# Will this change to a Trainium2 kernel pass its check?

The kernel runs 3 model parts in a row (sana, mpt1b, qwenmoe) on the 8 cores of one Trainium2 chip. It is written with Tile and Bass and kept as a source tree under src/, which a build step joins into one file. The check builds it, runs it in the instruction-level simulator with the race detector on, and compares the outputs with a reference. The source before the change passes.

## The change

~~~diff
--- a/src/common/stream.py
+++ b/src/common/stream.py
@@ -18,4 +18,17 @@
             sp.wait_ge(k.full[after % 4], after // 4 + 1)
         for slot_part, source in parts(k.buf[name]):
             sp.dma_start(out=slot_part, in_=source).then_inc(filled(k, name), 16)
+def trickle(k, loads):
+    sp = k.nc.sync
+    for name, _, _, parts, after in loads:
+        if after is not None:
+            sp.wait_ge(k.full[after % 4], after // 4 + 1)
+        for n, (slot_part, source) in enumerate(parts(k.buf[name])):
+            sem = filled(k, name + ".odd" if n % 2 else name)
+            if n >= 2:
+                sp.wait_ge(sem, 16 * (n // 2))
+            sp.dma_start(out=slot_part, in_=source).then_inc(sem, 16)
+def wait_trickled(k, engine, name, parts):
+    for n, half in enumerate((name, name + ".odd")):
+        engine.wait_ge(filled(k, half), 16 * ((parts + 1 - n) // 2))
 
--- a/src/mpt1b/config.py
+++ b/src/mpt1b/config.py
@@ -8,7 +8,7 @@
 QK, V, SCORE, ATTEND, OUT = (28, 30, 36), (29, 33, 39), (31, 37, 42), (34, 40, 45), (44, 47, 48)
 UP = ((49, 50), (55, 56), (60, 61))
 DOWN = ((51, 52, 53, 54), (58, 62, 64, 65), (66, 67, 68, 69))
-UP_PARTS, DOWN_PARTS = 4, (4, 4, 4, 4)
+FIRST_PARTS, UP_PARTS, DOWN_PARTS = 8, 4, (4, 4, 4, 4)
 LN_IN, PROBS, F_MID, F_UP = 28, 37, (43, 44, 45), ((46, 47), (50, 53), (60, 61))
 TURN, REDUCE, SIDE_END = 5, 9, 13
 G_A, G_M = 57, 73
--- a/src/mpt1b/ln_mid.py
+++ b/src/mpt1b/ln_mid.py
@@ -1,11 +1,11 @@
 from src.common import ln_cols
 from src.common.exchange import arrival, gather_rows
-from src.common.stream import filled
-from src.mpt1b.config import COLS, DIM, F_MID, G_M
+from src.common.stream import wait_trickled
+from src.mpt1b.config import COLS, DIM, F_MID, FIRST_PARTS, G_M
 from src.sana.config import TILES as TILES0
 NORM = ln_cols.ColumnNorm("mmid", TILES0, 2, 5, COLS, DIM, F_MID, (128, 128), G_M)
 def share_means(k):
-    k.nc.vector.wait_ge(filled(k, "m.wo"), 16)
+    wait_trickled(k, k.nc.vector, "m.wo", FIRST_PARTS)
     ln_cols.share_means(k, NORM, "m.wo")
 def put_means(k):
     ln_cols.put_means(k, NORM, "m.wo")
--- a/src/mpt1b/plan.py
+++ b/src/mpt1b/plan.py
@@ -1,6 +1,6 @@
 from src.common.kit import BF, F32, P
 from src.common.stream import NARROW, narrow
-from src.mpt1b.config import CHUNKS, COLS, DIM, DOWN_PARTS, MID, UP_PARTS, QK, TILES, V
+from src.mpt1b.config import CHUNKS, COLS, DIM, DOWN_PARTS, FIRST_PARTS, MID, UP_PARTS, QK, TILES, V
 from src.sana import config as sana
 CORE = ("core_a", "core_b", "hbm")
 SHARDS = {
@@ -54,8 +54,9 @@
 }
 def out_rows(k, i):
     return k.buf[f"m.h2T{i}"][:].rearrange("p c f -> p (c f)").rearrange("p (r c) -> p r c", r=8)
-def _chunks(source):
-    return lambda slot: [(slot[:, :, 0 : source.shape[1]], source.rearrange("(c p) n -> p c n", p=P))]
+def _chunks(source, n):
+    rows, width, each = source.rearrange("(c p) n -> p c n", p=P), source.shape[1], CHUNKS // n
+    return lambda slot: [(slot[:, each * j : each * (j + 1), 0:width], rows[:, each * j : each * (j + 1), :]) for j in range(n)]
 def _pieces(source, n):
     width = source.shape[1] // n
     rows = source.rearrange("(c p) n -> p c n", p=P)
@@ -63,7 +64,7 @@
 def loads(k):
     i, square, more, w = k.ins, (CHUNKS, COLS), (CHUNKS, COLS + 2), k.ins["mpt1b_w_up"]
     places = {"v": (10, None), "q": (0, sana.KV + 6), "k": (1, sana.KV + 7), "o": (11, None)}
-    first = [(f"m.w{n}", narrow(j), more if n == "o" else square, _chunks(i[f"mpt1b_w_{n}"][:, :]), after) for n, (j, after) in places.items()]
+    first = [(f"m.w{n}", narrow(j), more if n == "o" else square, _chunks(i[f"mpt1b_w_{n}"][:, :], FIRST_PARTS), after) for n, (j, after) in places.items()]
     free = (sana.QUERY + 3, sana.OUT + 3, sana.OUT + 3, sana.UP + 3)
     up = [(f"m.up{j}", narrow(2 + j), (4, MID), _pieces(w[512 * j : 512 * (j + 1), :], UP_PARTS), free[j]) for j in range(4)]
     w = i["mpt1b_w_down"]
--- a/src/mpt1b/qkv.py
+++ b/src/mpt1b/qkv.py
@@ -2,8 +2,8 @@
 from src.common.arena import SIDE
 from src.common.kit import BF, P
 from src.common.pe import chain, flip
-from src.common.stream import filled
-from src.mpt1b.config import CHUNKS, COLS, QK, TURN, V
+from src.common.stream import wait_trickled
+from src.mpt1b.config import CHUNKS, COLS, FIRST_PARTS, QK, TURN, V
 from src.mpt1b.ln_in import NORM
 def keys(k, i):
     nc, b, n = k.nc, k.buf, QK[i]
@@ -24,7 +24,7 @@
     nc.vector.tensor_copy(k.buf["m.v"][:, i, :], k.bank[n % 4][:, 0:COLS]).then_inc(k.free[n % 4], 1)
 def _product(k, i, n, cols, name):
     if i == 0:
-        k.nc.tensor.wait_ge(filled(k, name), 16)
+        wait_trickled(k, k.nc.tensor, name, FIRST_PARTS)
     pairs = [(k.buf["m.h"][:, i, c, :], k.buf[name][:, c, :]) for c in range(CHUNKS)]
     return chain(k.nc, k.bank[n % 4][:, cols], pairs)
 def turn(k, i):
--- a/src/sana/order.py
+++ b/src/sana/order.py
@@ -27,7 +27,8 @@
     stream.issue(k, loads[2:3])
     out.load(k)
     out.add_bias(k)
-    stream.issue(k, loads[3:])
+    stream.issue(k, loads[3:6])
+    stream.trickle(k, loads[6:])
 def attention(k):
     acts.use(k, acts.LOG_EXP)
     state.clear(k)
~~~

## Review

The change adds trickle and wait_trickled to src/common/stream.py and cuts the four first mpt1b weight loads into eight parts on two semaphores. This read is to show how filled, issue and narrow are defined in the present stream.py.

~~~text
$ cat -n src/common/stream.py | sed -n '1,40p'
1	from src.common.arena import start_of
2	from src.common.kit import BF, P
3	WIDE, NARROW = 10_368, 8_192
4	TAIL = 12 * NARROW + 64
5	def wide(j):
6	    return ("ring", WIDE * j)
7	def narrow(j):
8	    return ("ring", NARROW * j)
9	def place_loads(k, loads):
10	    for name, (region, offset), shape, _, _ in loads:
11	        k.buf[name] = k.nc.alloc_sbuf_tensor_at(name, [P, *shape], BF, offset=start_of(region) + offset)
12	def filled(k, name):
13	    return k.sem(f"filled.{name}")
14	def issue(k, loads):
15	    sp = k.nc.sync
16	    for name, _, _, parts, after in loads:
17	        if after is not None:
18	            sp.wait_ge(k.full[after % 4], after // 4 + 1)
19	        for slot_part, source in parts(k.buf[name]):
20	            sp.dma_start(out=slot_part, in_=source).then_inc(filled(k, name), 16)
~~~

The stream.py lines showed filled as a named semaphore from k.sem, narrow as ring offset 8192*j, and issue as one inc of 16 per part on sync. This grep asks where src/ waits on filled or issues loads.

~~~text
$ grep -rnE 'filled|issue\(|_chunks\(|stream\.|order\.load' src
src/mpt1b/down.py:5:from src.common.stream import filled
src/mpt1b/down.py:13:            nc.tensor.wait_ge(filled(k, f"m.down{j}"), 16 * DOWN_PARTS[j])
src/mpt1b/ln_mid.py:3:from src.common.stream import filled
src/mpt1b/ln_mid.py:8:    k.nc.vector.wait_ge(filled(k, "m.wo"), 16)
src/mpt1b/plan.py:57:def _chunks(source):
src/mpt1b/plan.py:66:    first = [(f"m.w{n}", narrow(j), more if n == "o" else square, _chunks(i[f"mpt1b_w_{n}"][:, :]), after) for n, (j, after) in places.items()]
src/mpt1b/up.py:4:from src.common.stream import filled
src/mpt1b/up.py:14:            nc.tensor.wait_ge(filled(k, f"m.up{j}"), 16 * UP_PARTS)
src/mpt1b/qkv.py:5:from src.common.stream import filled
src/mpt1b/qkv.py:27:        k.nc.tensor.wait_ge(filled(k, name), 16)
src/qwenmoe/project.py:3:from src.common.stream import filled
src/qwenmoe/project.py:23:        nc.tensor.wait_ge(filled(k, "q.w" + name), 16)
src/qwenmoe/plan.py:54:def _chunks(source):
src/qwenmoe/plan.py:66:    first = [(f"q.w{n}", at, square, _chunks(i[f"qwenmoe_w_{n}"][:, :]), after) for n, (at, after) in places.items()]
src/qwenmoe/plan.py:68:    last = [("q.wo", narrow(10), square, _chunks(i["qwenmoe_w_o"][:, :]), PROJECT)]
src/qwenmoe/attend.py:4:from src.common.stream import filled
src/qwenmoe/attend.py:84:        nc.tensor.wait_ge(filled(k, f"q.V{j}"), 16)
src/qwenmoe/out.py:4:from src.common.stream import filled
src/qwenmoe/out.py:9:    nc.tensor.wait_ge(filled(k, "q.wo"), 16)
src/qwenmoe/keys.py:3:from src.common.stream import filled
src/qwenmoe/keys.py:10:    nc.tensor.wait_ge(filled(k, slot), 16)
src/sana/ln_mid.py:4:from src.common.stream import filled
src/sana/ln_mid.py:11:    k.nc.vector.wait_ge(filled(k, "sana.wo"), 16 * OUT_PARTS)
src/sana/order.py:9:    plan.clear_chunks(k)
src/sana/order.py:16:    stream.issue(k, loads[0:1])
src/sana/order.py:18:    stream.issue(k, loads[1:2])
src/sana/order.py:20:    k.nc.gpsimd.wait_ge(stream.filled(k, "sana.wv"), 16 * plan.HEAD_PARTS)
src/sana/order.py:27:    stream.issue(k, loads[2:3])
src/sana/order.py:30:    stream.issue(k, loads[3:])
src/sana/project.py:5:from src.common.stream import filled
src/sana/project.py:28:            k.nc.tensor.wait_ge(filled(k, weight), 16 * HEAD_PARTS)
src/sana/plan.py:70:def clear_chunks(k):
src/sana/dense.py:3:from src.common.stream import filled
src/sana/dense.py:9:    nc.tensor.wait_ge(filled(k, weight), 16 * parts)
src/sana/up.py:6:from src.common.stream import filled
src/sana/up.py:16:    nc.tensor.wait_ge(filled(k, "sana.wup"), 16 * COL_PARTS)
src/schedule.py:39:        stream.place_loads(k, [*first, *m_first, *q_keys, *m_ups, *m_downs, *q_first, *q_last])
src/schedule.py:47:            stream.issue(k, [*m_ups, *m_downs])
src/schedule.py:51:            stream.issue(k, [q_keys[0], *q_first[:2]])
src/schedule.py:53:            stream.issue(k, [*q_first[2:], q_keys[1]])
(45 lines in all)
~~~

This grep asks where m.wv, m.wq, m.wk and m.wo are named in src/, to find each reader.

~~~text
$ grep -rnE 'm\.w[vqko]\b|m\.w\{|"m\.w|FIRST_PARTS|CHUNKS, COLS' src
src/mpt1b/ln_mid.py:8:    k.nc.vector.wait_ge(filled(k, "m.wo"), 16)
src/mpt1b/ln_mid.py:9:    ln_cols.share_means(k, NORM, "m.wo")
src/mpt1b/ln_mid.py:11:    ln_cols.put_means(k, NORM, "m.wo")
src/mpt1b/plan.py:3:from src.mpt1b.config import CHUNKS, COLS, DIM, DOWN_PARTS, MID, UP_PARTS, QK, TILES, V
src/mpt1b/plan.py:64:    i, square, more, w = k.ins, (CHUNKS, COLS), (CHUNKS, COLS + 2), k.ins["mpt1b_w_up"]
src/mpt1b/plan.py:66:    first = [(f"m.w{n}", narrow(j), more if n == "o" else square, _chunks(i[f"mpt1b_w_{n}"][:, :]), after) for n, (j, after) in places.items()]
src/mpt1b/qkv.py:6:from src.mpt1b.config import CHUNKS, COLS, QK, TURN, V
src/mpt1b/qkv.py:12:    for g, name in enumerate(("m.wq", "m.wk")):
src/mpt1b/qkv.py:22:    _product(k, i, n, slice(0, COLS), "m.wv").then_inc(k.full[n % 4], 1)
src/mpt1b/out.py:5:from src.mpt1b.config import CHUNKS, COLS, OUT
src/mpt1b/out.py:14:    chain(nc, acc, [(b["m.mixT"][:, i, c, :], b["m.wo"][:, c, :]) for c in range(CHUNKS)]).then_inc(k.full[n % 4], 1)
src/qwenmoe/project.py:5:from src.qwenmoe.config import ANGLE_PARTS, BIAS_PARTS, CHUNKS, COLS, GROUP, PROJECT, QK_ROWS, QKV_ROWS, RMS, ROWS, V_ROWS
src/qwenmoe/plan.py:4:from src.qwenmoe.config import CHUNKS, COLS, EXTRA, GROUP, PAIRS, PAST, PROJECT, QK_ROWS, QKV_ROWS, ROWS, TOKENS
src/qwenmoe/plan.py:63:    i, square = k.ins, (CHUNKS, COLS)
src/qwenmoe/out.py:5:from src.qwenmoe.config import CHUNKS, COLS, OUT, TOKENS
src/sana/plan.py:4:from src.sana.config import BROW, CHUNKS, COLS, DIM, HEAD_COLS, ONES, REPEATED, TILES
src/sana/plan.py:106:    heads, cols, more = (CHUNKS, HEAD_COLS), (CHUNKS, COLS), (CHUNKS, COLS + 2)
src/sana/dense.py:4:from src.sana.config import BROW_PARTS, CHUNKS, COLS
src/sana/up.py:7:from src.sana.config import B_M, B_UP, BIAS, BLOCKS, BROW_PARTS, CHUNKS, COLS, F_UP, UP
~~~

The greps gave qkv.py:27 and ln_mid.py:8 as waits on the four first loads, and out.py:14 as another reader of m.wo. This read asks what order src/schedule.py gives to first, m_first and later sync work.

~~~text
$ cat -n src/schedule.py | sed -n '1,80p'
1	from contextlib import ExitStack
2	from src.common import acts, consts, exchange, pe, stream
3	from src.common.arena import open_arena, place
4	from src.common.kit import Kit, P
5	from src.common.pool import PoolQueue
6	from src.common.section import finish, section
7	from src.mpt1b import alibi
8	from src.mpt1b import down as m_down
9	from src.mpt1b import ln_in as m_ln_in
10	from src.mpt1b import ln_mid as m_ln_mid
11	from src.mpt1b import order as mpt1b
12	from src.mpt1b import plan as m_plan
13	from src.mpt1b import up as m_up
14	from src.qwenmoe import attend as q_attend
15	from src.qwenmoe import keys
16	from src.qwenmoe import out as q_out
17	from src.qwenmoe import plan as q_plan
18	from src.qwenmoe import project as q_project
19	from src.qwenmoe import rows as q_rows
20	from src.qwenmoe import tables
21	from src.sana import order as sana
22	from src.sana import plan
23	from src.sana.config import ROWS
24	def store_rows(k, out, t, rows):
25	    k.nc.sync.dma_start(out=k.outs[out][t * P : (t + 1) * P, :], in_=rows.rearrange("p r c -> p (r c)"))
26	def run(tc, ins, outs):
27	    with ExitStack() as stack:
28	        k = Kit(tc, ins, outs)
29	        k.pool = PoolQueue(k.nc)
30	        open_arena(stack, k)
31	        consts.tables(k)
32	        alibi.table(k)
33	        tables.table(k)
34	        for buffers in (consts.BUFFERS, plan.BUFFERS, m_plan.BUFFERS, m_plan.MLP_BUFFERS, q_plan.EARLY_BUFFERS, q_plan.BUFFERS):
35	            place(k, buffers)
36	        first = plan.loads(k)
37	        m_first, m_ups, m_downs = m_plan.loads(k)
38	        q_keys, q_first, q_last = q_plan.loads(k)
39	        stream.place_loads(k, [*first, *m_first, *q_keys, *m_ups, *m_downs, *q_first, *q_last])
40	        with section(k, "rows"):
41	            sana.load(k, [*first, *m_first])
42	            sana.attention(k)
43	            sana.mlp(k)
44	            for i in range(3):
45	                m_ln_in.keep_residual(k, i)
46	            exchange.wait(k, k.nc.sync, "y0", 1)
47	            stream.issue(k, [*m_ups, *m_downs])
48	            mpt1b.attention(k)
49	            mpt_mlp(k)
50	            m_up.wait_input(k, k.nc.sync)
51	            stream.issue(k, [q_keys[0], *q_first[:2]])
52	            q_rows.wait_parts(k, k.nc.sync)
53	            stream.issue(k, [*q_first[2:], q_keys[1]])
54	        with tc.If(k.core == 0):
55	            for t in range(4):
56	                store_rows(k, 0, ROWS[t], plan.out_rows(k, t))
57	        with section(k, "tokens"):
58	            qwen_attention(k, q_last)
59	            last_rows(k)
60	        with tc.If(k.core == 0):
61	            for i in range(3):
62	                store_rows(k, 1, i, m_plan.out_rows(k, i))
63	            k.nc.sync.dma_start(out=outs[2][:, :], in_=q_plan.out_rows(k).rearrange("t r c -> t (r c)"))
64	def mpt_mlp(k):
65	    acts.use(k, acts.GELU)
66	    m_ln_mid.root(k, 0)
67	    m_up.step(k, 0, 0)
68	    m_ln_mid.turn(k, 2)
69	    m_ln_mid.share(k, 2)
70	    m_ln_mid.root(k, 1)
71	    m_up.step(k, 0, 1)
72	    m_up.turn(k, 0, 0)
73	    m_up.turn(k, 0, 1)
74	    m_ln_mid.root(k, 2)
75	    for c in range(4):
76	        m_down.step(k, 0, c)
77	    q_rows.send_parts(k)
78	    q_project.load(k)
79	    q_attend.clear(k)
80	    m_up.step(k, 1, 0)
~~~

The same greps put the q, k, v wait in src/mpt1b/qkv.py. This read asks at which i the wait is issued, where the reads of m.wq, m.wk and m.wv lie, and which engine holds the wait.

~~~text
$ cat -n src/mpt1b/qkv.py | sed -n '1,60p'
1	from src.common import ln_rows
2	from src.common.arena import SIDE
3	from src.common.kit import BF, P
4	from src.common.pe import chain, flip
5	from src.common.stream import filled
6	from src.mpt1b.config import CHUNKS, COLS, QK, TURN, V
7	from src.mpt1b.ln_in import NORM
8	def keys(k, i):
9	    nc, b, n = k.nc, k.buf, QK[i]
10	    ln_rows.wait_turned(k, NORM, i)
11	    nc.tensor.wait_ge(k.free[n % 4], n // 4)
12	    for g, name in enumerate(("m.wq", "m.wk")):
13	        last = _product(k, i, n, slice(COLS * g, COLS * (g + 1)), name)
14	    last.then_inc(k.full[n % 4], 1)
15	    if i >= 2:
16	        nc.scalar.wait_ge(k.full[SIDE], TURN + i - 1)
17	    nc.scalar.wait_ge(k.full[n % 4], n // 4 + 1)
18	    nc.scalar.copy(b["m.qk"][:, i % 2, :], k.bank[n % 4][:, :]).then_inc(k.free[n % 4], 1)
19	def values(k, i):
20	    nc, n = k.nc, V[i]
21	    nc.tensor.wait_ge(k.free[n % 4], n // 4)
22	    _product(k, i, n, slice(0, COLS), "m.wv").then_inc(k.full[n % 4], 1)
23	    nc.vector.wait_ge(k.full[n % 4], n // 4 + 1)
24	    nc.vector.tensor_copy(k.buf["m.v"][:, i, :], k.bank[n % 4][:, 0:COLS]).then_inc(k.free[n % 4], 1)
25	def _product(k, i, n, cols, name):
26	    if i == 0:
27	        k.nc.tensor.wait_ge(filled(k, name), 16)
28	    pairs = [(k.buf["m.h"][:, i, c, :], k.buf[name][:, c, :]) for c in range(CHUNKS)]
29	    return chain(k.nc, k.bank[n % 4][:, cols], pairs)
30	def turn(k, i):
31	    nc, b = k.nc, k.buf
32	    n = QK[i]
33	    nc.tensor.wait_ge(k.free[n % 4], n // 4 + 1)
34	    nc.tensor.wait_ge(k.free[SIDE], TURN + i)
35	    bank = k.bank[SIDE][:].bitcast(BF)
36	    flip(nc, bank, [b["m.qk"][:, i % 2, P * g : P * (g + 1)] for g in range(4)], b["ident"]).then_inc(k.full[SIDE], 1)
37	    nc.vector.wait_ge(k.full[SIDE], TURN + i + 1)
38	    out = b["m.qkT"][:, :, P * i : P * (i + 1)]
39	    nc.vector.tensor_copy(out, bank[:, 0:512].rearrange("p (g f) -> p g f", g=4)).then_inc(k.free[SIDE], 1)
~~~

The grep named src/sana/plan.py:106 as the shape line of its loads. This read asks how many loads Sana has, so that the cut at index 6 in order.py can be placed.

~~~text
$ cat -n src/sana/plan.py | sed -n '66,140p'
66	        rows = source[0:2176, cols].rearrange("(k p) c -> p k c", p=P)
67	        last = [(slot[0:ONES, 17, :], source[2176:DIM, cols]), (slot[ONES : ONES + 1, 17, :], bias[cols].unsqueeze(0))]
68	        return [(slot[:, 0:17, :], rows), *last]
69	    return parts
70	def clear_chunks(k):
71	    v, b = k.nc.vector, k.buf
72	    for name in ("sana.wk", "sana.wv", "sana.wq"):
73	        v.memset(b[name][ONES:P, 17, :], 0.0)
74	    v.memset(b["sana.wo"][0:REPEATED, 14, :], 0.0)
75	    for name in ("sana.wup", "sana.wdown"):
76	        v.memset(b[name][96:P, 17, :], 0.0)
77	    v.memset(b["h"][ONES:P, :, 17, :], 0.0).then_inc(k.sem("chunks"), 1)
78	    v.wait_ge(k.sem("chunks"), 1)
79	    v.memset(b["h"][ONES : ONES + 1, :, 17, :], 1.0).then_inc(k.sem("chunks"), 1)
80	def _by_core(source, rows):
81	    n = DIM // rows
82	    per = source[0 : rows * n].rearrange("(r f) c -> r f c", f=rows)
83	    def parts(slot):
84	        out = [(slot[:, g : 2 * n : 2, 0:COLS], per[:, P * g : P * (g + 1), :].rearrange("r p c -> p r c")) for g in range(2)]
85	        if n == 7:
86	            first = 7 * rows - REPEATED
87	            out.append((slot[REPEATED:P, 14, 0:COLS], source[first + REPEATED : first + P, :]))
88	            out.append((slot[:, 15, 0:COLS], source[first + P : first + 256, :]))
89	        return out
90	    return parts
91	def _rests(source, rows):
92	    def parts(slot):
93	        first = [rows * r + 256 for r in range(7)] + [DIM - 32 if rows == HEAD_COLS else 0]
94	        out = [(slot[16 * r : 16 * r + 16, 16:18, 0:COLS], source[f : f + 32, :].rearrange("(h p) c -> p h c", h=2)) for r, f in enumerate(first) if f]
95	        if rows == COLS:
96	            out += [(slot[112:128, 16, :], source[2216:2232, :]), (slot[112:120, 17, :], source[2232:2240, :])]
97	        return out
98	    return parts
99	def load_rests(k):
100	    for name, rows in (("wo", HEAD_COLS), ("wup", COLS), ("wdown", COLS)):
101	        source = k.ins["sana_w_o" if name == "wo" else "sana_w_m" + name[1:]]
102	        for out, in_ in _rests(source, rows)(k.buf["sana." + name]):
103	            k.nc.gpsimd.dma_start(out=out, in_=in_).then_inc(k.sem(f"rest.sana.{name}"), 16)
104	def loads(k):
105	    i = k.ins
106	    heads, cols, more = (CHUNKS, HEAD_COLS), (CHUNKS, COLS), (CHUNKS, COLS + 2)
107	    return [
108	        ("sana.wk", wide(0), heads, _heads(k, i["sana_w_k"], i["sana_b_k"]), None),
109	        ("sana.wv", wide(1), heads, _heads(k, i["sana_w_v"], i["sana_b_v"]), None),
110	        ("sana.wq", wide(2), heads, _heads(k, i["sana_w_q"], i["sana_b_q"]), None),
111	        ("sana.wo", wide(3), more, _by_core(i["sana_w_o"], HEAD_COLS), None),
112	        ("sana.wup", wide(4), cols, _by_core(i["sana_w_mup"], COLS), None),
113	        ("sana.wdown", wide(5), cols, _by_core(i["sana_w_mdown"], COLS), None),
114	    ]
115	HEAD_PARTS, OUT_PARTS, COL_PARTS = 3, 4, 2
116	OUT_RESTS, COL_RESTS = 8, 9
~~~

The stream.py lines showed that filled goes through k.sem with a name. This read asks whether kit.py holds any limit, reset or cache.

~~~text
$ cat -n src/common/kit.py | sed -n '1,80p'
1	from concourse import mybir
2	from src.common.section import Named
3	BF = mybir.dt.bfloat16
4	F32 = mybir.dt.float32
5	ALU = mybir.AluOpType
6	ACT = mybir.ActivationFunctionType
7	AX = mybir.AxisListType
8	P = 128
9	CORES = 8
10	class Kit:
11	    def __init__(self, tc, ins, outs):
12	        self.tc, self.nc = tc, tc.nc
13	        self.ins, self.outs = ins, outs
14	        self.buf = Named()
15	        self.table = {}
16	        self.sems = {}
17	        self.sent = 0
18	    @property
19	    def bank(self):
20	        return _Banks(self.buf)
21	    def sem(self, name):
22	        if name not in self.sems:
23	            self.sems[name] = self.tc.alloc_semaphore(name)
24	        return self.sems[name]
25	class _Banks:
26	    def __init__(self, buf):
27	        self.buf = buf
28	    def __getitem__(self, b):
29	        return self.buf[f"bank{b}"]
~~~

The reads showed six Sana loads, so loads[6:] is m_first: the four mpt1b loads on sync, before the Sana attention. Hazards so far: a later sync step that others need, m.wo's reader in out.py:14, and semaphore supply. This grep asks which lines of src/ put work on the sync engine after them.

~~~text
$ grep -rnE '\bsync\b|\bsp\.' src
src/qwenmoe/project.py:15:    k.nc.sync.wait_ge(k.free[SIDE], REDUCE + 1)
src/qwenmoe/project.py:16:    k.nc.sync.dma_start(out=k.buf["q.res"][:], in_=k.buf["m.ys"][1:ROWS:2, 0, :]).then_inc(k.sem("q.res"), 16)
src/sana/order.py:13:    k.core = k.nc.sync.partition_id()
src/sana/order.py:14:    k.head0 = plan.first_column(k.nc.sync, k.core)
src/sana/order.py:15:    k.nc.sync.wait_ge(k.sem("chunks"), 2)
src/sana/order.py:17:    ln_in.load(k, 1, k.nc.sync)
src/sana/order.py:26:        ln_in.load(k, t, k.nc.sync)
src/sana/out.py:12:        k.nc.sync.dma_start(out=k.buf["xres"][:, t, :], in_=source[:, ROWS[t], :]).then_inc(k.sem("xres"), 16)
src/schedule.py:25:    k.nc.sync.dma_start(out=k.outs[out][t * P : (t + 1) * P, :], in_=rows.rearrange("p r c -> p (r c)"))
src/schedule.py:46:            exchange.wait(k, k.nc.sync, "y0", 1)
src/schedule.py:50:            m_up.wait_input(k, k.nc.sync)
src/schedule.py:52:            q_rows.wait_parts(k, k.nc.sync)
src/schedule.py:63:            k.nc.sync.dma_start(out=outs[2][:, :], in_=q_plan.out_rows(k).rearrange("t r c -> t (r c)"))
src/common/stream.py:15:    sp = k.nc.sync
src/common/stream.py:18:            sp.wait_ge(k.full[after % 4], after // 4 + 1)
src/common/stream.py:20:            sp.dma_start(out=slot_part, in_=source).then_inc(filled(k, name), 16)
~~~

The qkv.py lines named the config of mpt1b as the source of CHUNKS. This grep asks for the values of CHUNKS, COLS, DIM and the other counts.

~~~text
$ grep -rnE '^[A-Z_0-9, ]+ = ' src
src/mpt1b/down.py:8:LAST, HALF = TILES - 1, COLS // 2
src/mpt1b/ln_mid.py:6:NORM = ln_cols.ColumnNorm("mmid", TILES0, 2, 5, COLS, DIM, F_MID, (128, 128), G_M)
src/mpt1b/config.py:1:TILES = 3
src/mpt1b/config.py:2:DIM = 2048
src/mpt1b/config.py:3:CHUNKS = 16
src/mpt1b/config.py:4:COLS = 256
src/mpt1b/config.py:5:HEAD = 128
src/mpt1b/config.py:6:SCALE = 0.088388348
src/mpt1b/config.py:7:MID = 1024
src/mpt1b/config.py:8:QK, V, SCORE, ATTEND, OUT = (28, 30, 36), (29, 33, 39), (31, 37, 42), (34, 40, 45), (44, 47, 48)
src/mpt1b/config.py:9:UP = ((49, 50), (55, 56), (60, 61))
src/mpt1b/config.py:10:DOWN = ((51, 52, 53, 54), (58, 62, 64, 65), (66, 67, 68, 69))
src/mpt1b/config.py:11:UP_PARTS, DOWN_PARTS = 4, (4, 4, 4, 4)
src/mpt1b/config.py:12:LN_IN, PROBS, F_MID, F_UP = 28, 37, (43, 44, 45), ((46, 47), (50, 53), (60, 61))
src/mpt1b/config.py:13:TURN, REDUCE, SIDE_END = 5, 9, 13
src/mpt1b/config.py:14:G_A, G_M = 57, 73
src/mpt1b/plan.py:5:CORE = ("core_a", "core_b", "hbm")
src/mpt1b/plan.py:6:SHARDS = {
src/mpt1b/plan.py:10:BUFFERS = {
src/mpt1b/plan.py:48:MLP_BUFFERS = {
src/mpt1b/ln_in.py:5:FIRST = ((range(0, 5), False), (range(5, 10), True), (range(10, 16), False))
src/mpt1b/ln_in.py:6:OTHER = ((range(0, 5), True), (range(5, 10), True), (range(10, 16), False))
src/mpt1b/ln_in.py:7:NORM = ln_rows.RowNorm("mln", TILES0, 512, 0, LN_IN, (FIRST, OTHER, OTHER), DIM, G_A, None)
src/qwenmoe/config.py:1:TOKENS = 16
src/qwenmoe/config.py:2:DIM = 2048
src/qwenmoe/config.py:3:CHUNKS = 16
src/qwenmoe/config.py:4:COLS = 256
src/qwenmoe/config.py:5:HEAD = 128
src/qwenmoe/config.py:6:PAST = 256
src/qwenmoe/config.py:7:SCALE = 0.088388348
src/qwenmoe/config.py:8:ROWS = 32
src/qwenmoe/config.py:9:GROUP, PAIRS = 32, 8
src/qwenmoe/config.py:10:QK_ROWS, V_ROWS, QKV_ROWS = 64, 64, 96
src/qwenmoe/config.py:11:SUM, PROJECT, SCORE, MIX, OUT, ACC_END = 57, 59, 63, 70, 71, 72
src/qwenmoe/config.py:12:KEYS = (48, 49, 51, 54, 55, 56, 58, 59)
src/qwenmoe/config.py:13:RMS, F_QUERY, F_PROBS, F_MIX, FLIP_END = 52, 57, 62, 63, 64
src/qwenmoe/config.py:14:SQUARES = 8
src/qwenmoe/config.py:15:G_A = 75
src/qwenmoe/config.py:16:BIAS_PARTS, ANGLE_PARTS = 3, 2
src/qwenmoe/config.py:17:EPS = 1e-6
(102 lines in all)
~~~

The grep showed ln_mid.py calling share_means and put_means of ln_cols with m.wo. This read of src/common/ln_cols.py asks which engines touch the weight tile there.

~~~text
$ cat -n src/common/ln_cols.py | sed -n '1,56p'
1	from dataclasses import dataclass
2	from src.common.consts import EPS
3	from src.common.exchange import arrival, gather_rows
4	from src.common.kit import ACT, ALU, AX
5	from src.common.norm import inverse_root_on_pool, stats
6	from src.common.outbox import turn_out
7	@dataclass(frozen=True)
8	class ColumnNorm:
9	    tag: str
10	    tiles: int
11	    sums: int
12	    means: int
13	    cols: int
14	    width: int
15	    flips: tuple
16	    blocks: tuple
17	    gain: int
18	def share_means(k, s, weight, rows=None):
19	    nc, b, sem = k.nc, k.buf, k.sem("mid_w")
20	    sums, chunks = b[s.tag + "ws"], b[weight].shape[1]
21	    nc.vector.tensor_reduce(sums[:, 0:chunks], b[weight][:, :, 0 : s.cols], AX.X, ALU.add).then_inc(sem, 1)
22	    if rows is not None:
23	        nc.vector.tensor_reduce(sums[:, chunks : chunks + 1], b[rows][:], AX.X, ALU.add).then_inc(sem, 1)
24	    k.pool.wait_ge(sem, s.sums + (1 if rows is None else 2))
25	    gather_rows(k, b[s.tag + "wg"][:], sums[:], arrival(k, s.tag + "w", 0))
26	def put_means(k, s, weight):
27	    nc, b, sem = k.nc, k.buf, k.sem("mid_m")
28	    mean, back, w = b[s.tag + "wm"], b[s.tag + "wb"], b[weight]
29	    chunks = w.shape[1]
30	    high, low = w[:, :, s.cols], w[:, :, s.cols + 1]
31	    nc.vector.wait_ge(arrival(k, s.tag + "w", 0), 16)
32	    nc.vector.tensor_reduce(back[:], b[s.tag + "wg"][:].rearrange("p r c -> p c r"), AX.X, ALU.add).then_inc(sem, 1)
33	    nc.vector.wait_ge(sem, s.means + 1)
34	    nc.vector.tensor_scalar(mean[:], back[:], 1.0 / s.width, None, ALU.mult).then_inc(sem, 1)
35	    nc.vector.wait_ge(sem, s.means + 2)
36	    nc.vector.tensor_copy(high, mean[:, 0:chunks]).then_inc(sem, 1)
37	    nc.vector.wait_ge(sem, s.means + 3)
38	    nc.vector.tensor_copy(back[:, 0:chunks], high).then_inc(sem, 1)
39	    nc.vector.wait_ge(sem, s.means + 4)
40	    nc.vector.tensor_tensor(low, mean[:, 0:chunks], back[:, 0:chunks], op=ALU.subtract).then_inc(sem, 1)
41	def center(k, s, i, n, acc, before, first, x1, z):
42	    nc, b = k.nc, k.buf
43	    mean = b[s.tag + "mean"][:, i : i + 1]
44	    nc.vector.wait_ge(k.full[n % 4], n // 4 + 1)
45	    nc.vector.tensor_reduce(mean, acc[:, s.cols : s.cols + 2], AX.X, ALU.add).then_inc(k.sem("mid_c"), 1)
46	    nc.vector.tensor_tensor(x1, acc[:, 0 : s.cols], before, op=ALU.add).then_inc(k.free[n % 4], 1)
47	    if i >= 2:
48	        m = s.flips[i - 2]
49	        nc.vector.wait_ge(k.full[4 + m % 3], m // 3 + 1)
50	    nc.vector.wait_ge(k.sem("mid_c"), s.tiles + i + 1)
51	    nc.vector.wait_ge(k.free[n % 4], n // 4 + 1)
52	    nc.vector.tensor_scalar(z[:, i % 2, 0 : s.cols], x1, mean, first, ALU.subtract, ALU.subtract).then_inc(k.sem("mid_z"), 1)
53	def share(k, s, i, x1):
54	    nc, b, sem = k.nc, k.buf, k.sem("mid_s")
55	    stats(nc, b[s.tag + "st"][:, i], x1, s.cols).then_inc(sem, 1)
56	    k.pool.wait_ge(sem, s.tiles + i + 1)
~~~

share_means and put_means touch m.wo on vector. The grep put the last reader of m.wo at src/mpt1b/out.py:14. This read asks whether a wait stands ahead of every product that reads m.wo.

~~~text
$ cat -n src/mpt1b/out.py | sed -n '1,40p'
1	from src.common import ln_cols
2	from src.common.exchange import wait
3	from src.common.pe import chain
4	from src.mpt1b import ln_mid
5	from src.mpt1b.config import CHUNKS, COLS, OUT
6	def step(k, i):
7	    nc, b = k.nc, k.buf
8	    n = OUT[i]
9	    if i == 0:
10	        nc.tensor.wait_ge(k.sem("mid_m"), ln_mid.NORM.means + 5)
11	    wait(k, nc.tensor, "mmix", i)
12	    nc.tensor.wait_ge(k.free[n % 4], n // 4)
13	    acc = k.bank[n % 4][:, 0 : COLS + 2]
14	    chain(nc, acc, [(b["m.mixT"][:, i, c, :], b["m.wo"][:, c, :]) for c in range(CHUNKS)]).then_inc(k.full[n % 4], 1)
15	    nc.vector.wait_ge(k.sem("m.res"), i + 1)
16	    ln_cols.center(k, ln_mid.NORM, i, n, acc, b["m.res"][:, i, :], b["mlnmv"][:, i, 0:1], b["m.x1"][:, i, :], b["m.zs"])
~~~

The question for the check is whether every part is waited for and four further semaphores still fit.

## Verdict

1. The change cuts m.wv, m.wq, m.wk and m.wo into eight parts each along the chunk axis, all columns in every part, on two semaphores, through trickle. sana/plan.py:107-114 has six loads, so loads[6:] is exactly m_first. CHUNKS is 16, so eight parts of two chunks cover the chunk axis of each tile.
2. Counts: part n waits for 16*(n//2) on its own semaphore before its increment, so each semaphore has one transfer in flight. Readers wait for 16*(9//2) = 64 and 16*(8//2) = 64, the full totals, which earlier increments cannot reach.
3. Readers: qkv.py:27 held the tensor engine at 16; it now waits for both halves. ln_mid.py:8 does so on vector before share_means. out.py:10 waits for mid_m at means+5, which follows on vector (ln_cols.py:21-40), so the m.wo product stays ordered.
4. Overwrites: slots and the KV+6 and KV+7 waits are unchanged, and each wait stands ahead of the first part.
5. Blocking: besides the KV+6 and KV+7 waits that issue also had, trickle stops sync for its own transfers already issued. Later sync work comes after m_first as before, so no new cycle appears.
6. Open: four more semaphores through kit.py:23. No limit that applies to this kernel was read. It is the risk that weighs most.

Forecast: passes.

## The check

~~~text
tile_stack_sana_mpt1b_qwenmoe.py: 46 modules, 1935 lines
Relative error of output 0 in the simulator: 2.824e-03
Relative error of output 1 in the simulator: 4.236e-03
Relative error of output 2 in the simulator: 5.108e-03
1 passed
~~~

## What the pass rests on

The check passed with three outputs near the reference, so four further semaphores fit, which closes the open point. The wait for the odd half in wait_trickled is the chosen guard. The question is whether the race detector reports a reader of one of the four tiles once that half is no longer waited for.

In wait_trickled the second pass waits for 64 on the .odd semaphore, which orders parts 1, 3, 5 and 7 before the readers. Without it, sync's own waits still put parts 1 and 3 before part 6, because sync waits for 32 on .odd at n = 5. Part 5 is waited for at n = 7, after part 6 was issued, and part 7 is waited for nowhere in trickle or wait_trickled. The vector reduction of m.wo in ln_cols.share_means, or a product in qkv.py, should then race with a transfer.

~~~diff
--- a/src/common/stream.py
+++ b/src/common/stream.py
@@ -29,6 +29,6 @@
                 sp.wait_ge(sem, 16 * (n // 2))
             sp.dma_start(out=slot_part, in_=source).then_inc(sem, 16)
 def wait_trickled(k, engine, name, parts):
-    for n, half in enumerate((name, name + ".odd")):
+    for n, half in enumerate((name,)):
         engine.wait_ge(filled(k, half), 16 * ((parts + 1 - n) // 2))
 
~~~

The build should succeed and the run should end with a RaceCondition from the race detector, a data race, likely at the vector tensor_reduce of m.wo in ln_cols.py line 21 against the sync dma_start in trickle.

~~~text
tile_stack_sana_mpt1b_qwenmoe.py: 46 modules, 1935 lines
E   concourse.bass_interp.WorkerRaceCondition: Worker process crashed during simulation: 1 (exit code 1), 2 (exit code 1), 3 (exit code 1), 4 (exit code 1), 5 (exit code 1), 6 (exit code 1), 7 (exit code 1), 8 (exit code 1)
E   Worker 1 raised bass_rust.RaceCondition: Single-core race (core 0)
E   READ(timed_kernel/m.wo_238) without proper synchronization with prior op WRITE(timed_kernel/m.wo_238) that updates filled.m.wo.odd to 64, but this READ only waited on filled.m.wo.odd >= 48. The prior op is SDMA packets on HWDGE queue of SP (qSPDynamicHW) engines 0,1,2,3,4,5,6,7,8,9,10,11,12,13,14,15 (#55 on engine 0).
E   Prior Instruction I-412 :  SP DMACopy wait:S[filled.m.wo.odd]>=48 out=[dt.bfloat16@timed_kernel/m.wo_238_set+3612:[[4128, 128], [258, 2], [1, 256]]] in=[dt.bfloat16@mpt1b_w_o_set+458752:[[256, 128], [32768, 2], [1, 256]]] queue=qSPDynamicHW mode=Copy oob_is_err=True cce_op=AluOpType.bypass single_packet=False ant_dge_precooked=True  update:S[filled.m.wo.odd]+=16 layer=timed_kernel
E   Current Instruction I-1473 : DVE TensorReduce wait:S[filled.m.wo]>=64 out=[dt.float32@timed_kernel/mmidws_169_set:[[16, 128], [1, 16]]] in=[dt.bfloat16@timed_kernel/m.wo_238_set:[[4128, 128], [258, 16], [1, 256]]] op=AluOpType.add axis=AxisListType.X  update:S[mid_w]++1 layer=timed_kernel
E   Prior WRITE AP: PhysicalAccessPattern(ap=[[4128, 128], [258, 2], [1, 256]], offset=3612, dtype=dt.bfloat16, dynamic_ap_info=None, memref='timed_kernel/m.wo_238', memsetref='timed_kernel/m.wo_238_set', shape_register=None, bass_ap=None)
E   Current READ AP: PhysicalAccessPattern(ap=[[4128, 128], [258, 16], [1, 256]], offset=0, dtype=dt.bfloat16, dynamic_ap_info=None, memref='timed_kernel/m.wo_238', memsetref='timed_kernel/m.wo_238_set', shape_register=None, bass_ap=None)
E   Shadow view of prior WRITE:609
E   Shadow view of current READ:1029
E   Prior Instruction Traceback:
E     File "test_sim_stack_sana_mpt1b_qwenmoe.py", line 1161, in test_tile_stack_sana_mpt1b_qwenmoe
E       _rtest()
E     File "test_sim_stack_sana_mpt1b_qwenmoe.py", line 867, in test_tile_stack_sana_mpt1b_qwenmoe
E       _ret = tile_stack_sana_mpt1b_qwenmoe_kernel(tc, ins, outs)
E     File "src/main.py:8, in tile_stack_sana_mpt1b_qwenmoe_kernel
E       schedule__run(tc, ins, outs)
E     File "src/schedule.py:41, in schedule__run
E       sana_order__load(k, [*first, *m_first])
E     File "src/sana/order.py:31, in sana_order__load
E       common_stream__trickle(k, loads[6:])
E     File "src/common/stream.py:30, in common_stream__trickle
E       sp.dma_start(out=slot_part, in_=source).then_inc(sem, 16)
E   Current Instruction Traceback:
E     File "test_sim_stack_sana_mpt1b_qwenmoe.py", line 1161, in test_tile_stack_sana_mpt1b_qwenmoe
E       _rtest()
E     File "test_sim_stack_sana_mpt1b_qwenmoe.py", line 867, in test_tile_stack_sana_mpt1b_qwenmoe
E       _ret = tile_stack_sana_mpt1b_qwenmoe_kernel(tc, ins, outs)
E     File "src/main.py:8, in tile_stack_sana_mpt1b_qwenmoe_kernel
E       schedule__run(tc, ins, outs)
E     File "src/schedule.py:43, in schedule__run
E       sana_order__mlp(k)
E     File "src/sana/order.py:109, in sana_order__mlp
E       mpt1b_ln_mid__share_means(k)
E     File "src/mpt1b/ln_mid.py:9, in mpt1b_ln_mid__share_means
E       common_ln_cols__share_means(k, mpt1b_ln_mid__NORM, "m.wo")
E     File "src/common/ln_cols.py:21, in common_ln_cols__share_means
E       nc.vector.tensor_reduce(sums[:, 0:chunks], b[weight][:, :, 0 : s.cols], common_kit__AX.X, common_kit__ALU.add).then_inc(sem, 1)
E   caused by RuntimeError: in instruction I-1473: OpDebugInfo(OpDebugInfoData { op_name: None, tensorizer_id: None, filename: Some("tile_stack_sana_mpt1b_qwenmoe.py"), lineno: Some(832), bass_funcname: Some("common_ln_cols__share_means"), kernel_name: Some("test_tile_stack_sana_mpt1b_qwenmoe:timed_kernel"), 
E   (The other workers' errors are in this exception's `raised`, and on stderr.)
1 failed
~~~

## Why

In src/common/stream.py, trickle splits the eight parts of each first mpt1b weight between two semaphores, and wait_trickled waits for 64 on each, their full totals. The run without the .odd wait bears this out for m.wo: on core 0 the vector reduction in ln_cols.py:21 raced with the transfer to chunks 14 and 15 (offset 3612 over 258), which raises filled.m.wo.odd to 64. The message credits the read with 48, so it shows part 7 open, not part 5. The runs do not isolate the waits inside trickle, nor those in qkv.py for m.wq, m.wk and m.wv. In both passing versions the vector waited for the full count of each semaphore raised by m.wo's load before reducing it; without one semaphore's wait, the last part raced.

Read before the verdict: src/common/stream.py:1-40, src/schedule.py:1-80, src/mpt1b/qkv.py:1-60, src/sana/plan.py:66-140, src/common/kit.py:1-80, src/common/ln_cols.py:1-56, src/mpt1b/out.py:1-40.
